# Will this change to a Trainium2 kernel pass its check?

The kernel runs 4 model parts in a row (lintf, samvit, mingru, tinystar) on the 8 cores of one Trainium2 chip. It is written with Tile and Bass and kept as a source tree under src/, which a build step joins into one file. The check builds it, runs it in the instruction-level simulator with the race detector on, and compares the outputs with a reference. The source before the change passes.

## The change

~~~diff
--- a/src/mingru/windows.py
+++ b/src/mingru/windows.py
@@ -26,5 +26,5 @@
     turned = bf16(p.bank[3])[:, 0 : 4 * N].rearrange("p (k r) -> p k r", k=4)
     piece = p.dve.after(m).tensor_copy(t("m.piece"), turned[:, :, 0 : C.SENT])
     low.free, twin.free, high.free, p.bank[3].free = y, s, c, piece
-    return piece
+    return piece, c
 
--- a/src/schedule.py
+++ b/src/schedule.py
@@ -69,9 +69,9 @@
             exchange.to_first(p, "y0", [(p.gathered["y0"], t("l.pair")[:, 1, :])], None)
             halves = exchange.scatter(p, "halves", t("s.halves"), t("s.part"), part, "R (m S j) c -> S (R m j) c", m=4, j=4)
             p.stream.through("m.gate", after=halves.here)
-        with p.section("mingru"):
+        with p.section("mingru_tinystar"):
             p.act.engine.preload_act_table(FN.Silu)
-            piece = m_windows.stage(p, None)
+            piece, y1 = m_windows.stage(p, None)
             pieces = exchange.gather(p, "pieces", t("m.pieces"), t("m.piece").rearrange("p k r -> p (k r)"), piece)
             p.stream.through("m.up", after=pieces.here)
             ready = ahead(p)
@@ -82,12 +82,11 @@
             p.stream.through("m.down", after=trail.here)
             m_mlp.early(p)
             warm.spin(p, 1, 10)
-            m_mlp.stage(p, trail)
-        with p.section("tinystar"):
+            y2 = m_mlp.stage(p, trail)
             t_query.prepare(p)
             p.stream.through("t.vn")
-            q, k, v = t_query.stage(p)
-            exchange.to_first(p, "y1y2", [(p.gathered["y1"], t("m.y1")), (p.gathered["y2"], t("m.y2"))], None)
+            q, k, v = t_query.stage(p, y2)
+            exchange.to_first(p, "y1y2", [(p.gathered["y1"], t("m.y1")), (p.gathered["y2"], t("m.y2"))], [y1, y2])
             mT = t_attend.stage(p, q, k, v)
             h2 = t_mlp.project(p, mT)
             h2s = exchange.gather(p, "h2s", t("t.h2s"), t("t.h2T").rearrange("p k r -> p (k r)"), h2)
--- a/src/tinystar/query.py
+++ b/src/tinystar/query.py
@@ -27,19 +27,19 @@
         lane = p.pe.after(mark, p.bank[bank].free)
         m = (lane if n == 5 else lane.quiet).transpose(dst[:, n * B : n * B + B], xn[:, s], p.t("ident")[:B, :B])
     return m, dst.rearrange("p (k r) -> p k r", k=6)
-def stage(p):
+def stage(p, y2):
     t, cols = p.t, p.t("t.cols")
     x = t("m.y2")[:B, :]
-    root = statistics(p, x, C.CHUNKS, t("stat"), t("mean"), t("root")[:, 0:1], C.EPS, None)
+    root = statistics(p, x, C.CHUNKS, t("stat"), t("mean"), t("root")[:, 0:1], C.EPS, y2)
     xn = centred(p, t("t.xn")[:, 0:512], x, t("mean"), t("root")[:, 0:1], root)
     m, src = turned(p, t("t.xn")[:, 0:512], REPEATED, 0, xn)
     hT = affine(p, t("t.hT"), src, C.TILES_A, C.GAIN_A, C.BIAS_A, m)
     p.bank[0].free = hT
-    p.doubled = p.dve.tensor_copy(t("t.wk")[:, :, 1, :], t("t.wk")[:, :, 0, :])
+    p.doubled = p.dve.after(p.stream.mark("t.wk")).tensor_copy(t("t.wk")[:, :, 1, :], t("t.wk")[:, :, 0, :])
     p.stream.through("t.down", after=hT)
     q, qb = None, p.bank[1]
     for j in range(6):
-        q = chain(p, qb.ap[:, j * B : j * B + B], cols_by(t("t.hT"), t("t.wq"), slice(j * 128, j * 128 + 128)), hT)
+        q = chain(p, qb.ap[:, j * B : j * B + B], cols_by(t("t.hT"), t("t.wq"), slice(j * 128, j * 128 + 128)), [hT, p.stream.mark("t.wq")])
     out = qb.ap[:, 0 : 6 * B].rearrange("p (k r) -> p k r", k=6)
     bias = cols[:, C.BIAS_Q : C.BIAS_Q + 6].rearrange("p (k a) -> p k a", a=1).to_broadcast([128, 6, B])
     q = p.dve.after(q).tensor_tensor(t("t.hf"), out, bias, ALU.add)
@@ -62,7 +62,7 @@
 def new_rows(p, hT):
     t, vb = p.t, p.bank[3]
     steps = rows_by(t("t.hT"), t("t.wv"), slice(0, 64)) + [bias_row(p, t("t.rows"), C.ROW_V, slice(0, 64), B)]
-    v = chain(p, vb.ap[:B, 0:64], steps, [hT, vb.free])
+    v = chain(p, vb.ap[:B, 0:64], steps, [hT, vb.free, p.stream.mark("t.wv")])
     vb.free = p.act.after(v).copy(t("t.vnew"), vb.ap[:B, 0:64])
     return vb.free
 def new_values(p, v):
~~~

## Review

The diff merges the sections "mingru" and "tinystar" in src/schedule.py into one named "mingru_tinystar" and passes y1, y2 and stream marks as explicit waits. This read of the schedule is to find out what surrounds the removed section boundary, which calls run in the merged body, and in what order the stream transfers are issued.

~~~text
$ cat -n src/schedule.py | sed -n '36,112p'
36	    t_query.ahead(p)
37	    p.dve.tensor_scalar(p.t("t.eighth"), p.t("t.rows")[0:2, :], 0.125, None, ALU.mult)
38	    return ready
39	def run(tc, ins, outs):
40	    with ExitStack() as stack, tc.manual_schedule():
41	        p = Program(tc, ins, outs, PLAN, stack)
42	        t, nc = p.t, p.nc
43	        p.stream.add(l_loads.batches(p))
44	        side = nc.vector.snap(nc.vector.partition_id() // 4)
45	        p.gathered = slots.gathered(p)
46	        with p.section("lintf"):
47	            p.stream.through("l.rows2")
48	            core = nc.sync.partition_id()
49	            fill(p, core)
50	            consts.make(p)
51	            nc.gpsimd.remote_dma_hostgen_rebase()
52	            k, mine = l_attend.stage(p)
53	            states = exchange.gather(p, "states", t("l.states"), t("l.mine").rearrange("p j f -> p (j f)"), mine)
54	            p.stream.through("s.rows", after=states.here)
55	            y = l_mlp.stage(p, l_mix.stage(p, k, states))
56	            warm.spin(p, 0, 10)
57	            rows = exchange.swap(p, "rows", t("l.pair")[:, 0, :], t("l.pair")[:, 1, :], y)
58	            p.stream.through("s.far", after=rows.here)
59	        with p.section("samvit"):
60	            s_attend.ahead(p)
61	            s_attend.prepare(p)
62	            qk, v = s_attend.stage(p, side)
63	            m_windows.prepare(p)
64	            mT = s_scores.stage(p, qk, v)
65	            heads = exchange.swap(p, "heads", t("s.other"), t("s.mT").rearrange("p j r -> p (j r)"), mT)
66	            p.stream.through("s.down1", after=heads.here)
67	            s_mlp.early(p, mT)
68	            part = s_mlp.stage(p, heads)
69	            exchange.to_first(p, "y0", [(p.gathered["y0"], t("l.pair")[:, 1, :])], None)
70	            halves = exchange.scatter(p, "halves", t("s.halves"), t("s.part"), part, "R (m S j) c -> S (R m j) c", m=4, j=4)
71	            p.stream.through("m.gate", after=halves.here)
72	        with p.section("mingru"):
73	            p.act.engine.preload_act_table(FN.Silu)
74	            piece = m_windows.stage(p, None)
75	            pieces = exchange.gather(p, "pieces", t("m.pieces"), t("m.piece").rearrange("p k r -> p (k r)"), piece)
76	            p.stream.through("m.up", after=pieces.here)
77	            ready = ahead(p)
78	            t_keys.turn(p, range(0, 12), (4, 5, 6, 7), t_keys.double(p))
79	            warm.spin(p, 1, 4)
80	            g = m_scan.stage(p, pieces, ready)
81	            trail = exchange.scatter(p, "trail", t("m.gT"), t("m.g"), g)
82	            p.stream.through("m.down", after=trail.here)
83	            m_mlp.early(p)
84	            warm.spin(p, 1, 10)
85	            m_mlp.stage(p, trail)
86	        with p.section("tinystar"):
87	            t_query.prepare(p)
88	            p.stream.through("t.vn")
89	            q, k, v = t_query.stage(p)
90	            exchange.to_first(p, "y1y2", [(p.gathered["y1"], t("m.y1")), (p.gathered["y2"], t("m.y2"))], None)
91	            mT = t_attend.stage(p, q, k, v)
92	            h2 = t_mlp.project(p, mT)
93	            h2s = exchange.gather(p, "h2s", t("t.h2s"), t("t.h2T").rearrange("p k r -> p (k r)"), h2)
94	            warm.spin(p, 6, 10)
95	            p.stream.hold(h2s.here)
96	        with tc.If(core == 0):
97	            outputs.by_rank(p, p.outs[0], p.gathered["y0"])
98	            outputs.by_fours(p, p.outs[1], p.gathered["y1"], 0, 16, 0)
99	            outputs.by_fours(p, p.outs[2], p.gathered["y2"], 7, 3, 0)
100	            outputs.by_fours(p, p.outs[2], p.gathered["y2"], 0, 7, 3)
101	        with p.section("tinystar_mlp"):
102	            shares = exchange.scatter(p, "shares", t("t.shares"), t("t.part"), t_mlp.stage(p, h2s), "R p (S c) -> S p R c")
103	            exchange.gather(p, "all", t("t.all"), t("t.y"), t_total.stage(p, shares))
104	        nc.scalar.dma_start(out=p.outs[3], in_=t("t.all").rearrange("p s c -> p (s c)"))
~~~

The schedule shows that the boundary removed at line 86 lay between m_mlp.stage and t_query.prepare, and that line 78 calls t_keys.turn before it. The call p.section comes from class Program; this read of src/common/program.py is to find what a section's end does to tiles, banks, semaphores and engines, and whether the name selects a plan.

~~~text
$ cat -n src/common/program.py | sed -n '1,75p'
1	from contextlib import contextmanager
2	from src.common.arena import Arena
3	from src.common.lanes import EPOCH, Lane
4	from src.common.stream import Stream
5	class Bank:
6	    def __init__(self, ap):
7	        self.ap, self.free = ap, None
8	class Program:
9	    def __init__(self, tc, ins, outs, plan, stack):
10	        self.tc, self.nc = tc, tc.nc
11	        nc = tc.nc
12	        self.ins = {k: v[tuple(slice(None) for _ in v.shape)] for k, v in ins.items()}
13	        self.outs = [v[:, :] for v in outs]
14	        engines = dict(pe=nc.tensor, act=nc.scalar, dve=nc.vector, pool=nc.gpsimd)
15	        self.lanes = {k: Lane(k, e, tc.alloc_semaphore("lane_" + k)) for k, e in engines.items()}
16	        self.pe, self.act, self.dve, self.pool = (self.lanes[k] for k in engines)
17	        self.arena = Arena(tc, plan, stack)
18	        self.pairs = self.arena.pairs
19	        self.bank = [Bank(self.pairs[i // 2][:, i % 2, :]) for i in range(8)]
20	        self.stream = Stream(self)
21	        self.entered = False
22	    def t(self, name):
23	        return self.arena.ap(name)
24	    @contextmanager
25	    def section(self, name):
26	        done = {}
27	        EPOCH[0] += 1
28	        with self.tc.tile_critical(name=name, done=done):
29	            for lane in self.lanes.values():
30	                lane.begin()
31	            for bank in self.bank:
32	                bank.free = None
33	            self.stream.begin()
34	            self.finished, self.foreign = {}, []
35	            yield
36	            self.stream.finish(done)
37	            for sem, count, ap in self.foreign:
38	                done.setdefault((sem, count), []).append(whole(ap))
39	            for lane in self.lanes.values():
40	                assert lane.covered, f"{name}: the last instructions of {lane.name} raise nothing"
41	                if lane.count:
42	                    late = [whole(a) for n, a in lane.touched.items() if n not in self.finished]
43	                    done.setdefault((lane.sem, lane.count), []).extend(late)
44	            for tensor, mark in self.finished.values():
45	                done.setdefault((mark.sem, mark.count), []).append(tensor)
46	    def finish(self, ap, mark):
47	        self.finished[ap.tensor.name] = (whole(ap), mark)
48	def whole(ap):
49	    t = ap.tensor
50	    return t[tuple(slice(None) for _ in t.shape)]
~~~

Program.section at lines 25-45 of src/common/program.py sets every bank.free to None, raises EPOCH, calls lane.begin and stream.begin, and lists touched tensors in done; no plan choice by name appears there. This read of src/common/lanes.py is to find what Lane.begin, after, quiet and the EPOCH check do with marks of an earlier section.

~~~text
$ cat -n src/common/lanes.py | sed -n '1,80p'
1	EPOCH = [0]
2	class Mark:
3	    def __init__(self, sem, count):
4	        self.sem, self.count, self.epoch = sem, count, EPOCH[0]
5	class Quiet:
6	    def __init__(self, lane):
7	        self.lane = lane
8	    def __getattr__(self, op):
9	        return lambda *args, **how: self.lane.issue(op, False, args, how)
10	class Lane:
11	    def __init__(self, name, engine, sem):
12	        self.name, self.engine, self.sem = name, engine, sem
13	        self.quiet = Quiet(self)
14	        self.begin()
15	    def begin(self):
16	        self.count, self.covered, self.seen, self.touched = 0, True, {}, {}
17	    def after(self, *marks):
18	        for m in marks:
19	            if isinstance(m, (list, tuple)):
20	                self.after(*m)
21	            elif m is not None and m.epoch == EPOCH[0] and self.seen.get(id(m.sem), 0) < m.count:
22	                self.engine.wait_ge(m.sem, m.count)
23	                self.seen[id(m.sem)] = m.count
24	        return self
25	    def issue(self, op, marked, args, how):
26	        for a in (*args, *how.values()):
27	            tensor = getattr(a, "tensor", None)
28	            if tensor is not None and tensor.name not in self.touched:
29	                self.touched[tensor.name] = a
30	        inst = getattr(self.engine, op)(*args, **how)
31	        self.covered = marked
32	        if not marked:
33	            return None
34	        inst.then_inc(self.sem, 1)
35	        self.count += 1
36	        return Mark(self.sem, self.count)
37	    def __getattr__(self, op):
38	        return lambda *args, **how: self.issue(op, True, args, how)
~~~

Lane.after at lines 17-24 of src/common/lanes.py emits a wait only for a mark of the current EPOCH, and no wait for an unmarked tile; after the merge the removed boundary no longer orders anything between the two bodies. This read of src/tinystar/query.py asks which tiles and banks prepare and stage use, and with which marks.

~~~text
$ cat -n src/tinystar/query.py | sed -n '1,80p'
1	from src.common.isa import ALU, FN
2	from src.common.mm import bias_col, bias_row, chain, cols_by, rows_by
3	from src.common.norm import centred, statistics
4	from src.common.turn import bf16
5	from src.common.vectors import JOINED, REPEATED, SIX, columns, hidden
6	from src.tinystar import config as C
7	B = C.SEQS
8	def ahead(p):
9	    t, pool = p.t, p.pool
10	    parts = [(t("t.wide"), JOINED), (t("t.wide"), SIX), (t("t.tall"), [slice(0, 128)]), (t("t.bias"), hidden(3))]
11	    columns(p, t("t.cols"), parts, 3, p.stream.mark("t.vec"), p.act)
12	    pool.tensor_copy(t("t.swap")[:, 0:64], t("ident")[:, 64:128])
13	    pool.tensor_copy(t("t.swap")[:, 64:128], t("ident")[:, 0:64])
14	    pool.after(p.stream.mark("t.vec")).tensor_copy(t("t.sel"), t("t.pick"))
15	def prepare(p):
16	    pool, t = p.pool, p.t
17	    p.act.engine.preload_act_table(FN.Exp)
18	    p.zeros = [pool.memset(t("t.qq"), 0.0), pool.memset(t("t.pr")[:, :, 1, 320:384], 0.0)]
19	def affine(p, out, src, tiles, gain, bias, mark):
20	    four = p.t("t.cols")[:, tiles : tiles + 24].rearrange("p (k v) -> p k v", v=4)
21	    column = lambda v: four[:, :, v : v + 1].to_broadcast([128, 6, B])
22	    m = p.dve.after(mark).tensor_tensor(p.t("t.hf"), src, column(gain), ALU.mult)
23	    return p.dve.after(m).tensor_tensor(out, p.t("t.hf"), column(bias), ALU.add)
24	def turned(p, xn, tiles, bank, mark):
25	    dst = bf16(p.bank[bank])[:, 0 : 6 * B]
26	    for n, s in enumerate(tiles):
27	        lane = p.pe.after(mark, p.bank[bank].free)
28	        m = (lane if n == 5 else lane.quiet).transpose(dst[:, n * B : n * B + B], xn[:, s], p.t("ident")[:B, :B])
29	    return m, dst.rearrange("p (k r) -> p k r", k=6)
30	def stage(p):
31	    t, cols = p.t, p.t("t.cols")
32	    x = t("m.y2")[:B, :]
33	    root = statistics(p, x, C.CHUNKS, t("stat"), t("mean"), t("root")[:, 0:1], C.EPS, None)
34	    xn = centred(p, t("t.xn")[:, 0:512], x, t("mean"), t("root")[:, 0:1], root)
35	    m, src = turned(p, t("t.xn")[:, 0:512], REPEATED, 0, xn)
36	    hT = affine(p, t("t.hT"), src, C.TILES_A, C.GAIN_A, C.BIAS_A, m)
37	    p.bank[0].free = hT
38	    p.doubled = p.dve.tensor_copy(t("t.wk")[:, :, 1, :], t("t.wk")[:, :, 0, :])
39	    p.stream.through("t.down", after=hT)
40	    q, qb = None, p.bank[1]
41	    for j in range(6):
42	        q = chain(p, qb.ap[:, j * B : j * B + B], cols_by(t("t.hT"), t("t.wq"), slice(j * 128, j * 128 + 128)), hT)
43	    out = qb.ap[:, 0 : 6 * B].rearrange("p (k r) -> p k r", k=6)
44	    bias = cols[:, C.BIAS_Q : C.BIAS_Q + 6].rearrange("p (k a) -> p k a", a=1).to_broadcast([128, 6, B])
45	    q = p.dve.after(q).tensor_tensor(t("t.hf"), out, bias, ALU.add)
46	    q = p.dve.after(q).tensor_scalar(t("t.qT"), t("t.hf"), C.SCALE, None, ALU.mult)
47	    s = chain(p, p.bank[0].ap[:, 0 : 6 * B], [(t("t.swap"), t("t.qT").rearrange("p k r -> p (k r)"))], [q, p.bank[0].free])
48	    swapped = p.bank[0].ap[:, 0 : 6 * B].rearrange("p (k r) -> p k r", k=6)
49	    marks = []
50	    for lo, even, odd in ((0, t("t.qT"), swapped), (64, swapped, t("t.qT"))):
51	        for first, src in ((0, even), (6, odd)):
52	            dst, part = t("t.qq")[lo : lo + 64, :, first : first + 6], src[lo : lo + 64, :, :].rearrange("p k r -> p r k")
53	            marks.append(p.act.after(s, p.zeros).copy(dst, part) if src is swapped else p.dve.after(s, p.zeros).tensor_copy(dst, part))
54	    p.bank[0].free = marks
55	    return marks, new_key(p, hT), new_rows(p, hT)
56	def new_key(p, hT):
57	    t, kb = p.t, p.bank[2]
58	    wk = t("t.wk").rearrange("p k a e -> p k (a e)")
59	    k = chain(p, kb.ap[:, 0:B], cols_by(t("t.hT"), wk, slice(0, 128)) + [bias_col(p, t("t.rows"), C.ROW_K, slice(0, 128), B)], [hT, p.doubled])
60	    kb.free = p.act.after(k).copy(t("t.kT")[64:128, :, 2, 64], kb.ap[64:128, 0:B])
61	    return kb.free
62	def new_rows(p, hT):
63	    t, vb = p.t, p.bank[3]
64	    steps = rows_by(t("t.hT"), t("t.wv"), slice(0, 64)) + [bias_row(p, t("t.rows"), C.ROW_V, slice(0, 64), B)]
65	    v = chain(p, vb.ap[:B, 0:64], steps, [hT, vb.free])
66	    vb.free = p.act.after(v).copy(t("t.vnew"), vb.ap[:B, 0:64])
67	    return vb.free
68	def new_values(p, v):
69	    t, marks = p.t, []
70	    for bank, seqs in ((0, range(0, 8)), (1, range(8, B))):
71	        for b in seqs:
72	            lane = p.pe.after(v, p.bank[bank].free)
73	            out = p.bank[bank].ap[64:65, (b % 8) * 64 : (b % 8) * 64 + 64]
74	            m = (lane if b == seqs[-1] else lane.quiet).matmul(out, t("ident")[:B, b : b + 1], t("t.vnew"), start=True, stop=True)
75	        marks.append((bank, seqs, m))
76	    return marks
77	def keep_values(p, part):
78	    bank, seqs, m = part
79	    src = p.bank[bank].ap[64:65, 0 : 64 * len(seqs)].rearrange("p (b e) -> p b e", e=64)
80	    dst = p.t("t.vn")[64:65, seqs[0] : seqs[-1] + 1, 5, :]
~~~

The lines show bank 1 (line 42) and bank 2 (line 59) written without bank.free, t.qq and t.pr zeroed at line 18 without a wait, and t.swap, t.cols and t.rows read without a mark. Open hazards: bytes shared with mingru tiles, those banks, those tables, and stream t.vn. Where does src/tinystar/plan.py place the t tiles?

~~~text
$ cat -n src/tinystar/plan.py | sed -n '1,70p'
1	from src.common.arena import pack
2	from src.common.isa import BF16, F32
3	FIRST, A, M, S = "l_attend", "t_attend", "t_mlp", "t_sum"
4	PLAN = [
5	    *pack("const", 4608, ("s_attend", S), [
6	        ("t.wide", (4, 768), BF16),
7	        ("t.cols", (128, 60), F32),
8	        ("t.tall", (6, 128), BF16),
9	        ("t.sel", (12, 96), BF16),
10	        ("t.swap", (128, 128), BF16),
11	    ]),
12	    *pack("const", 15616, (FIRST, S), [
13	        ("t.bias", (1, 384), BF16),
14	        ("t.rows", (4, 768), BF16),
15	        ("t.eighth", (2, 768), BF16),
16	        ("t.pick", (12, 96), F32),
17	    ]),
18	    *pack("w4", 0, (FIRST, A), [
19	        ("t.kn", (128, 12, 6, 64), BF16),
20	        ("t.vn", (128, 12, 6, 64), BF16),
21	        ("t.kT", (128, 12, 3, 128), BF16),
22	    ]),
23	    *pack("w1", 36864, ("s_attend", A), [
24	        ("t.wq", (128, 6, 768), BF16),
25	        ("t.wk", (128, 6, 2, 64), BF16),
26	        ("t.wv", (128, 6, 64), BF16),
27	    ]),
28	    *pack("w2", 20480, ("m_scan", S), [
29	        ("t.wo", (128, 6, 768), BF16),
30	        ("t.up", (128, 6, 384), BF16),
31	        ("t.down", (128, 3, 768), BF16),
32	    ]),
33	    *pack("act", 2048, (A, S), [
34	        ("t.xn", (12, 768), BF16),
35	        ("t.hT", (128, 6, 12), BF16),
36	        ("t.hf", (128, 6, 12), F32),
37	        ("t.qT", (128, 6, 12), BF16),
38	        ("t.qq", (128, 12, 32), BF16),
39	        ("t.yT", (128, 6, 12), BF16),
40	        ("t.vnew", (12, 64), BF16),
41	        ("t.top", (128, 3), F32),
42	        ("t.tot", (128, 3, 2), F32),
43	        ("t.inv", (128, 3), F32),
44	        ("t.mix", (128, 3, 64), BF16),
45	        ("t.mT", (128, 6, 12), BF16),
46	        ("t.h2T", (128, 6, 12), BF16),
47	        ("t.x1", (12, 768), BF16),
48	        ("t.hid", (128, 3, 96), BF16),
49	    ]),
50	    *pack("w2", 0, (A, S), [
51	        ("t.pr", (128, 3, 2, 384), BF16),
52	        ("t.prT", (128, 3, 6, 128), BF16),
53	    ]),
54	    *pack("w2", 9216, (M, S), [
55	        ("t.part", (96, 768), BF16),
56	        ("t.y", (96, 96), BF16),
57	        ("t.sum", (96, 96), F32),
58	    ]),
59	]
~~~

The plan puts t.xn to t.hid in "act" from 2048 with phases t_attend to t_sum, and t.pr (3*2*384*2 = 4608 bytes) in "w2" from 0; t.kn, t.vn and t.kT sit in "w4". Whether mingru tiles lie there is still open. This read of src/common/arena.py asks how pack and ap turn phases and offsets into memory, and what waits a shared slot brings.

~~~text
$ cat -n src/common/arena.py | sed -n '1,80p'
1	from concourse import mybir
2	from src.common.isa import BF16, F32
3	STAGES = ("l_attend", "l_mlp", "s_attend", "s_mlp", "m_scan", "m_gates", "m_mlp", "t_attend", "t_mlp", "t_sum")
4	SIZES = {
5	    "const": 19968,
6	    "w1": 49152,
7	    "w2": 61440,
8	    "w3": 11264,
9	    "w4": 27648,
10	    "recv": 17664,
11	    "act": 22528,
12	}
13	START = {}
14	for _name, _size in SIZES.items():
15	    START[_name] = sum(SIZES[k] for k in START)
16	TOTAL = sum(SIZES.values())
17	WIDTH = {BF16: 2, F32: 4}
18	def pack(region, start, span, items):
19	    out, at = [], start
20	    for name, shape, dtype in items:
21	        free = WIDTH[dtype]
22	        for n in shape[1:]:
23	            free *= n
24	        out.append((name, START[region] + at, free, shape, dtype, (STAGES.index(span[0]), STAGES.index(span[1]))))
25	        at += (free + 31) // 32 * 32
26	    assert at <= SIZES[region], f"{region}: {at} bytes packed, {SIZES[region]} in the region"
27	    return out
28	def check(plan):
29	    assert len({p[0] for p in plan}) == len(plan), "two tensors of one name"
30	    for i, (a, at, n, _, _, span) in enumerate(plan):
31	        for b, bt, m, _, _, other in plan[:i]:
32	            if at < bt + m and bt < at + n and span[0] <= other[1] and other[0] <= span[1]:
33	                raise AssertionError(f"{a} and {b} share bytes in one stage")
34	class Arena:
35	    def __init__(self, tc, plan, stack):
36	        check(plan)
37	        nc = self.nc = tc.nc
38	        base = (nc.sbuf_base + 63) // 64 * 64
39	        pad = base - nc.sbuf_base
40	        stack.enter_context(nc.sbuf_tensor("arena", [128, TOTAL + pad], mybir.dt.uint8))
41	        self.plan = {p[0]: p for p in plan}
42	        self.base, self.placed = base, {}
43	        self.pairs = [stack.enter_context(nc.psum_tensor(f"pair{i}", [128, 2, 512], F32)) for i in range(4)]
44	    def ap(self, name):
45	        if name not in self.placed:
46	            _, at, _, shape, dtype, _ = self.plan[name]
47	            self.placed[name] = self.nc.alloc_sbuf_tensor_at(name, list(shape), dtype, offset=self.base + at)
48	        t = self.placed[name]
49	        return t[tuple(slice(None) for _ in shape_of(t))]
50	def shape_of(t):
51	    return t.shape
~~~

Arena.ap at lines 44-49 places fixed tensors at base plus offset and brings no wait; check compares byte ranges and stage spans, so the arena itself does not order a mingru tile under t.pr, t.xn or t.qq inside the merged section. This grep over src asks which mingru tiles and norm tiles are placed in "w2" near 0, in "act" from 2048, and in "w4".

~~~text
$ grep -rnE 'pack\(.*(m_|s_mlp)|\("m\.\w+", \(|\("(stat|mean|root)", \(' src
src/tinystar/plan.py:28:    *pack("w2", 20480, ("m_scan", S), [
src/common/slots.py:8:    ("m.pieces", (128, 8, 192), BF16),
src/common/slots.py:9:    ("m.gT", (128, 8, 40), BF16),
src/common/consts.py:8:    ("stat", (128, 2, 6), F32),
src/common/consts.py:9:    ("mean", (128, 2), F32),
src/common/consts.py:10:    ("root", (128, 4), F32),
src/mingru/plan.py:6:        ("m.vec", (2, 128), BF16),
src/mingru/plan.py:7:        ("m.cols", (128, 3), F32),
src/mingru/plan.py:8:        ("m.rows", (1, 512), BF16),
src/mingru/plan.py:9:        ("m.ga", (64, 512), BF16),
src/mingru/plan.py:10:        ("m.gm", (40, 512), BF16),
src/mingru/plan.py:11:        ("m.fold", (128, 64), BF16),
src/mingru/plan.py:12:        ("m.order", (64, 40), BF16),
src/mingru/plan.py:15:        ("m.wy", (128, 4, 128), BF16),
src/mingru/plan.py:16:        ("m.wu", (128, 4, 128), BF16),
src/mingru/plan.py:17:        ("m.wf", (128, 4, 128), BF16),
src/mingru/plan.py:18:        ("m.wo", (128, 8, 512), BF16),
src/mingru/plan.py:21:        ("m.gate", (128, 4, 1536), BF16),
src/mingru/plan.py:22:        ("m.up", (128, 4, 1536), BF16),
src/mingru/plan.py:23:        ("m.down", (128, 12, 512), BF16),
src/mingru/plan.py:25:    *pack("act", 0, (A, T), [("m.y1", (64, 768), BF16)]),
src/mingru/plan.py:27:        ("m.total", (64, 2), F32),
src/mingru/plan.py:28:        ("m.junk", (64, 512), BF16),
src/mingru/plan.py:29:        ("m.xn", (64, 512), BF16),
src/mingru/plan.py:30:        ("m.piece", (128, 4, 48), BF16),
src/mingru/plan.py:33:        ("m.th", (128, 320), F32),
src/mingru/plan.py:34:        ("m.keep", (128, 320), F32),
src/mingru/plan.py:35:        ("m.feed", (128, 320), F32),
src/mingru/plan.py:36:        ("m.trail", (128, 320), F32),
src/mingru/plan.py:37:        ("m.side", (128, 320), F32),
src/mingru/plan.py:38:        ("m.g", (128, 8, 40), BF16),
src/mingru/plan.py:41:        ("m.xn2", (40, 512), BF16),
src/mingru/plan.py:42:        ("m.h2T", (128, 4, 40), BF16),
src/mingru/plan.py:43:        ("m.sg", (128, 12, 40), F32),
src/mingru/plan.py:44:        ("m.hid", (128, 12, 40), BF16),
src/mingru/plan.py:45:        ("m.y2", (40, 512), BF16),
src/mingru/plan.py:46:        ("m.yT", (128, 4, 40), BF16),
~~~

The grep listed m.y1 in "act" at 0 and the mingru tile names, but the pack lines that give the starts of m.gate, m.down, m.hid and m.y2 carry phase variables and did not match. This read of src/mingru/plan.py asks for their regions, starts and phases, against t.pr in "w2" at 0 and t.xn to t.qq in "act" from 2048.

~~~text
$ cat -n src/mingru/plan.py | sed -n '1,60p'
1	from src.common.arena import pack
2	from src.common.isa import BF16, F32
3	FIRST, A, G, M, T = "l_attend", "m_scan", "m_gates", "m_mlp", "t_attend"
4	PLAN = [
5	    *pack("const", 1024, ("s_attend", M), [
6	        ("m.vec", (2, 128), BF16),
7	        ("m.cols", (128, 3), F32),
8	        ("m.rows", (1, 512), BF16),
9	        ("m.ga", (64, 512), BF16),
10	        ("m.gm", (40, 512), BF16),
11	        ("m.fold", (128, 64), BF16),
12	        ("m.order", (64, 40), BF16),
13	    ]),
14	    *pack("w3", 0, (FIRST, M), [
15	        ("m.wy", (128, 4, 128), BF16),
16	        ("m.wu", (128, 4, 128), BF16),
17	        ("m.wf", (128, 4, 128), BF16),
18	        ("m.wo", (128, 8, 512), BF16),
19	    ]),
20	    *pack("w1", 0, ("s_attend", M), [
21	        ("m.gate", (128, 4, 1536), BF16),
22	        ("m.up", (128, 4, 1536), BF16),
23	        ("m.down", (128, 12, 512), BF16),
24	    ]),
25	    *pack("act", 0, (A, T), [("m.y1", (64, 768), BF16)]),
26	    *pack("act", 2048, (A, M), [
27	        ("m.total", (64, 2), F32),
28	        ("m.junk", (64, 512), BF16),
29	        ("m.xn", (64, 512), BF16),
30	        ("m.piece", (128, 4, 48), BF16),
31	    ]),
32	    *pack("act", 5120, (A, M), [
33	        ("m.th", (128, 320), F32),
34	        ("m.keep", (128, 320), F32),
35	        ("m.feed", (128, 320), F32),
36	        ("m.trail", (128, 320), F32),
37	        ("m.side", (128, 320), F32),
38	        ("m.g", (128, 8, 40), BF16),
39	    ]),
40	    *pack("act", 12288, (A, T), [
41	        ("m.xn2", (40, 512), BF16),
42	        ("m.h2T", (128, 4, 40), BF16),
43	        ("m.sg", (128, 12, 40), F32),
44	        ("m.hid", (128, 12, 40), BF16),
45	        ("m.y2", (40, 512), BF16),
46	        ("m.yT", (128, 4, 40), BF16),
47	    ]),
48	]
~~~

The plan starts m.piece at m.xn's start plus length: "act" 2048+32+1024+1024 = 4128 to 4512, under t.qq at 2048+1536+160+288+160 = 4192, and weights m.gate to m.down end at w1 36864, where t.wq begins. This grep of src/mingru/mlp.py, called at line 85, asks what its stage returns as y2, and which engines write or read m.y2.

~~~text
$ grep -rnE '^.*$' src/mingru/mlp.py
1:from src.common.isa import ALU, FN
2:from src.common.mm import bias_row, chain
3:from src.common.norm import mean_square
4:from src.common.turn import bf16, turn
5:from src.common.thin import add_rows, turned_product
6:from src.common.vectors import FOUR
7:from src.common.warm import spin
8:from src.mingru import config as C
9:ALL = slice(0, 512)
10:RESIDUAL = 7
11:RING = ((1, 2), (3, 4), (5, 6))
12:def residual(p):
13:    return p.bank[RESIDUAL].ap[: C.ROWS, :]
14:def early(p):
15:    t = p.t
16:    chain(p, residual(p), [(t("m.order"), t("m.y1")[:, 0:512]), bias_row(p, t("m.rows"), 0, ALL, C.ROWS)], p.bank[RESIDUAL].free, part="first")
17:def onto(p, mark, bank):
18:    src, dst = p.bank[bank].ap[:, 0 : 4 * C.ROWS].rearrange("p (k r) -> p k r", k=4), p.t("m.yT")
19:    m = p.bank[bank].free = p.dve.after(mark).tensor_copy(dst, src)
20:    outs = [residual(p)[:, j * 128 : j * 128 + 128] for j in range(4)]
21:    return add_rows(p, outs, dst, m)
22:def stage(p, trail):
23:    t, rows = p.t, C.ROWS
24:    steps = [(r, t("m.gT")[:, r, :]) for r in range(8)]
25:    x1 = onto(p, turned_product(p, p.bank[2], t("m.wo"), steps, rows, 4, trail.there), 2)
26:    spin(p, 1, 6)
27:    root = t("root")[:, 0:1]
28:    m = mean_square(p, residual(p), t("m.xn2"), t("root")[:, 1:2], root, C.EPS, x1)
29:    xn = p.dve.after(m).scalar_tensor_tensor(t("m.xn2"), residual(p), root[:rows, :], t("m.gm"), ALU.mult, ALU.mult)
30:    (m,) = turn(p, t("m.xn2"), (0,), (FOUR,), xn)
31:    h2 = p.dve.after(m).tensor_copy(t("m.h2T"), bf16(p.bank[0])[:, 0 : 4 * rows].rearrange("p (k r) -> p k r", k=4))
32:    p.stream.through("t.wv", after=h2)
33:    hid = []
34:    for c, (gb, ub) in enumerate(RING):
35:        for b, w in ((gb, t("m.gate")), (ub, t("m.up"))):
36:            for n in range(4):
37:                j = 4 * c + n
38:                m = chain(p, p.bank[b].ap[:, n * rows : n * rows + rows], [(w[:, k, j * 128 : j * 128 + 128], t("m.h2T")[:, k, :]) for k in range(4)], [h2, p.stream.mark("m.gate", "m.up"), p.bank[b].free])
39:            if b == gb:
40:                view = lambda bank: bank.ap[:, 0 : 4 * rows].rearrange("p (n r) -> p n r", n=4)
(45 lines in all)
~~~

Lines 1-40 of src/mingru/mlp.py did not reach the return: 41-45 are missing. RING shows banks 1 to 6 are used there and line 38 waits on bank.free. This grep over src/mingru asks what mlp.stage returns, which mark c in windows.stage is, who writes m.y1 and m.y2, and who reads m.piece or runs on pool.

~~~text
$ grep -rnE 'm\.y1|m\.y2|return|\.free =|pool|m\.hid|m\.piece|m\.sg|p\.act|high|exchange' src/mingru
src/mingru/windows.py:9:    p.pool.tensor_tensor(t("m.fold"), ident[:, 0:64], ident[:, 64:128], ALU.add)
src/mingru/windows.py:10:    p.pool.tensor_copy(t("m.order")[:, 0 : C.CRIT], ident[:N, C.REST : C.ROWS])
src/mingru/windows.py:11:    p.pool.tensor_copy(t("m.order")[:, C.CRIT : C.ROWS], ident[:N, 0 : C.REST])
src/mingru/windows.py:14:    low, twin, high = p.bank[0], p.bank[1], p.bank[2]
src/mingru/windows.py:17:    c = chain(p, high.ap[:N, 0:256], [(fold, src[:, 512:768])], high.free)
src/mingru/windows.py:18:    y = p.dve.after(a).tensor_copy(t("m.y1")[:, 0:512], low.ap[:N, :])
src/mingru/windows.py:20:    s = p.act.after(b).activation(t("m.junk"), twin.ap[:N, :], FN.Square, accum_out=total)
src/mingru/windows.py:22:    s = p.pool.after(s).tensor_tensor(root, root, t("half")[:N, :], ALU.pow)
src/mingru/windows.py:23:    xn = p.dve.after(y, s).scalar_tensor_tensor(t("m.xn"), t("m.y1")[:, 0:512], root, t("m.ga"), ALU.mult, ALU.mult)
src/mingru/windows.py:24:    c = p.act.after(c).copy(t("m.y1")[:, 512:768], high.ap[:N, 0:256])
src/mingru/windows.py:27:    piece = p.dve.after(m).tensor_copy(t("m.piece"), turned[:, :, 0 : C.SENT])
src/mingru/windows.py:28:    low.free, twin.free, high.free, p.bank[3].free = y, s, c, piece
src/mingru/windows.py:29:    return piece
src/mingru/mlp.py:13:    return p.bank[RESIDUAL].ap[: C.ROWS, :]
src/mingru/mlp.py:16:    chain(p, residual(p), [(t("m.order"), t("m.y1")[:, 0:512]), bias_row(p, t("m.rows"), 0, ALL, C.ROWS)], p.bank[RESIDUAL].free, part="first")
src/mingru/mlp.py:19:    m = p.bank[bank].free = p.dve.after(mark).tensor_copy(dst, src)
src/mingru/mlp.py:21:    return add_rows(p, outs, dst, m)
src/mingru/mlp.py:41:                g = p.act.after(m).activation(t("m.sg")[:, 4 * c : 4 * c + 4, :], view(p.bank[gb]), FN.Silu)
src/mingru/mlp.py:42:        hid.append(p.dve.after(m, g).tensor_tensor(t("m.hid")[:, 4 * c : 4 * c + 4, :], view(p.bank[ub]), t("m.sg")[:, 4 * c : 4 * c + 4, :], ALU.mult))
src/mingru/mlp.py:43:    steps = [(t("m.hid")[:, j, :], t("m.down")[:, j, :], hid[j // 4], p.stream.mark("m.down")) for j in range(12)]
src/mingru/mlp.py:45:    return p.dve.after(m).tensor_copy(t("m.y2"), residual(p))
src/mingru/plan.py:25:    *pack("act", 0, (A, T), [("m.y1", (64, 768), BF16)]),
src/mingru/plan.py:30:        ("m.piece", (128, 4, 48), BF16),
src/mingru/plan.py:43:        ("m.sg", (128, 12, 40), F32),
src/mingru/plan.py:44:        ("m.hid", (128, 12, 40), BF16),
src/mingru/plan.py:45:        ("m.y2", (40, 512), BF16),
src/mingru/loads.py:16:    return own, [split("gate", "w_mgate"), split("up", "w_mup"), plain("down", "w_mdown")]
src/mingru/scan.py:7:    m = columns(p, t("m.cols")[:, 0:2], [(t("m.vec"), [slice(0, 128)])], 2, p.stream.mark("m.vec"), p.act)
src/mingru/scan.py:8:    return p.pool.after(m).tensor_scalar(t("m.cols")[:, 2:3], t("m.cols")[:, 1:2], C.SHIFT, 0.5, ALU.add, ALU.mult)
src/mingru/scan.py:12:    x = t("m.pieces").rearrange("p r (k m j) -> p k m r j", k=4, j=4)
src/mingru/scan.py:16:    a = p.act.after(mf, columns_ready).activation(th, f, FN.Tanh, bias=cols[:, 2:3], scale=0.5)
src/mingru/scan.py:18:    b = p.pool.after(a).tensor_scalar(feed, th, -0.5, 0.5, ALU.mult, ALU.add)
src/mingru/scan.py:20:    s = p.act.after(my).activation(side, y, FN.Silu)
src/mingru/scan.py:26:    return m
~~~

mlp.stage returns at line 45 the DVE write of m.y2; c at windows.py line 24 is the ACT write of m.y1 columns 512:768, columns 0:512 coming earlier from DVE at line 18. No m.piece reader besides the gather appears. This grep of src/common/exchange.py, after exchange.gather in schedule.py, asks what tells that m.piece has been sent, and which engine issues.

~~~text
$ grep -rnE '^.*$' src/common/exchange.py
1:from concourse.libnrt import CoreAddress, get_dma_mask_from_physical, logical_to_physical_core_id
2:from concourse.replica_groups import get_cc_xor_peer_info
3:from src.common.isa import GROUP
4:from src.common.lanes import Mark
5:CORES_PER_NODE = 128
6:TO_FIRST = 4 * 16 + 4 * 8
7:class Sent:
8:    def __init__(self, here, there):
9:        self.here, self.there = here, there
10:def _semaphores(p, name):
11:    return [p.tc.alloc_semaphore(f"{name}_{end}", fresh=True) for end in ("in", "out")]
12:def _track(p, arrived, n, dst, sent, m, src):
13:    p.foreign += [(arrived, n, dst), (sent, m, src)]
14:    return Sent(Mark(sent, m), Mark(arrived, n))
15:def flat(marks):
16:    if isinstance(marks, (list, tuple)):
17:        return [m for part in marks for m in flat(part)]
18:    return [] if marks is None else [marks]
19:def _broadcast(p, name, dst, src, ready, **how):
20:    arrived, sent = _semaphores(p, name)
21:    pool, last = p.nc.gpsimd, flat(ready)
22:    p.pool.after(last[:-1])
23:    if not p.entered:
24:        how["bir_kernel_barrier"], p.entered = GROUP, True
25:    trigger = pool.remote_dma_broadcast_einops(dst, src, remote_sem=arrived, local_sem=sent, **how)
26:    if last:
27:        trigger.wait_op(last[-1].sem, last[-1].count, "sem-ge")
28:    return _track(p, arrived, trigger.ins.remote_sem_inc(), dst, sent, pool.remote_dma_broadcast_local_sem_inc, src)
29:def gather(p, name, every, mine, ready):
30:    return _broadcast(p, name, every, mine, ready, repeat="R p f -> S p R f")
31:def scatter(p, name, out, mine, ready, pattern="R p S f -> S p R f", **sizes):
32:    return _broadcast(p, name, out, mine, ready, rearrange=pattern, sizes=sizes or None)
33:def swap(p, name, theirs, mine, ready):
34:    arrived, sent = _semaphores(p, name)
35:    pool = p.nc.gpsimd
36:    for arm in pool.switch_core_id(n=CORES_PER_NODE):
37:        peer = get_cc_xor_peer_info(arm.logical, 4)
38:        pool.wait_ge(ready.sem, ready.count)
39:        pool.remote_dma(theirs, mine, remote_sem=arrived, local_sem=sent, pid=peer.peer_pid, routing_id=peer.peer_routing_id, dma_engine_mask=peer.peer_dma_mask)
40:    n = bin(peer.peer_dma_mask).count("1")
(59 lines in all)
~~~

The sender's "sent" semaphore is pieces.here (lines 20-28), awaited by the stream at schedule.py line 76; a pool wait on pieces.here before t.qq is zeroed was not shown. This grep over src asks which waits pool takes in the norm helpers, how to_first treats a list, what issues the stream, and which t tiles readers in tinystar mark.

~~~text
$ grep -rnE 'stream\.mark\([^)]*"t\.|t\("t\.(wo|vn|pr)"\)|def to_first|(after|flat|wait_[a-z]+|wait_op)\(.*ready|p\.pool\.after|ALU\.pow|def (mark|through|hold|mean_square)|nc\.(sync|gpsimd)|"t\.wo"' src
src/tinystar/query.py:11:    columns(p, t("t.cols"), parts, 3, p.stream.mark("t.vec"), p.act)
src/tinystar/query.py:14:    pool.after(p.stream.mark("t.vec")).tensor_copy(t("t.sel"), t("t.pick"))
src/tinystar/query.py:18:    p.zeros = [pool.memset(t("t.qq"), 0.0), pool.memset(t("t.pr")[:, :, 1, 320:384], 0.0)]
src/tinystar/query.py:80:    dst = p.t("t.vn")[64:65, seqs[0] : seqs[-1] + 1, 5, :]
src/tinystar/query.py:81:    p.bank[bank].free = p.dve.after(m, p.stream.mark("t.vn")).tensor_copy(dst, src)
src/tinystar/mlp.py:12:    m = turned_product(p, p.bank[1], t("t.wo"), [(k, t("t.mT")[:, k, :]) for k in range(6)], B, 6, [mT, p.stream.mark("t.wo")], onto=True)
src/tinystar/mlp.py:28:    hid = up_gelu(p, t("t.hid"), x, t("t.up"), t("t.cols"), C.BIAS_UP, (0, 1, 2), h2s.there, [p.stream.mark("t.up")] * 3, per_bank=1)
src/tinystar/mlp.py:31:        steps = [(t("t.sel"), t("t.x1")[:, C.COLS[c]]), bias_row(p, t("t.eighth"), C.ROW_DOWN, C.COLS[c], C.TOTAL)] + [(t("t.hid")[:, j, :], t("t.down")[:, j, C.COLS[c]], hid[j], p.stream.mark("t.down")) for j in range(3)]
src/tinystar/plan.py:29:        ("t.wo", (128, 6, 768), BF16),
src/tinystar/loads.py:38:        Batch("t.vn", cache(p, core, "v", t("t.vn"))),
src/tinystar/attend.py:23:        m = p.act.after(top, p.zeros).activation(t("t.pr")[:, g, half, 0:n], pair[:, half, 0:n], FN.Exp, bias=t("t.top")[:, g : g + 1], accum_out=t("t.tot")[:, g, half : half + 1])
src/tinystar/attend.py:32:        k = (lane if j == 5 else lane.quiet).transpose(dst[:, j, :], t("t.pr")[:, g, j % 2, a : a + 128], t("ident"))
src/tinystar/attend.py:41:            lane = p.pe.after(m, p.stream.mark("t.vn"), v if j == 5 else None, p.bank[MIX].free)
src/tinystar/attend.py:43:            r = (lane if last else lane.quiet).matmul(out[rows, :], t("t.prT")[:n, g, j, rows], t("t.vn")[:n, b, j, :], start=j == 0, stop=j == 5)
src/tinystar/keys.py:8:            lane = p.pe.after(ready, bank.free)
src/schedule.py:48:            core = nc.sync.partition_id()
src/schedule.py:51:            nc.gpsimd.remote_dma_hostgen_rebase()
src/common/mm.py:4:        lane = p.pe.after(ready, marks)
src/common/turn.py:11:            lane = p.pe.after(ready, p.bank[b].free)
src/common/norm.py:6:        m = dve.after(ready).bn_stats(stat[:rows, i, :], part)
src/common/norm.py:9:    return p.pool.after(m).tensor_tensor(root[:rows, :], root[:rows, :], p.t("half")[:rows, :], ALU.pow)
src/common/norm.py:20:def mean_square(p, x, junk, total, root, eps, ready):
src/common/norm.py:22:    m = p.act.after(ready).activation(junk, x, FN.Square, accum_out=total[:rows, :])
src/common/norm.py:24:    return p.pool.after(m).tensor_tensor(root[:rows, :], root[:rows, :], p.t("half")[:rows, :], ALU.pow)
src/common/outputs.py:2:    p.nc.sync.dma_start(out=out.rearrange("(r p) f -> p r f", p=128), in_=gathered)
src/common/outputs.py:7:        p.nc.sync.dma_start(out=rows[first : first + count, j, :, :], in_=mine[at : at + count, j, :, :])
src/common/stream.py:19:    def through(self, name, after=None):
src/common/stream.py:26:    def hold(self, mark):
src/common/stream.py:28:            self.nc.sync.wait_ge(mark.sem, mark.count)
src/common/stream.py:40:        if engine is self.nc.sync:
src/common/stream.py:49:            self.nc.sync.wait_ge(oldest.sem, oldest.count)
src/common/stream.py:51:    def mark(self, *names):
src/common/vectors.py:32:        lane_ = p.pe.after(ready, p.ident_ready, p.bank[bank].free)
src/common/gelu.py:13:                lane = p.pe.after(ready, landed[g // per_bank], bank.free)
src/common/thin.py:5:            lane = p.pe.after(ready, marks, None if onto else bank.free)
src/common/exchange.py:21:    pool, last = p.nc.gpsimd, flat(ready)
src/common/exchange.py:22:    p.pool.after(last[:-1])
src/common/exchange.py:35:    pool = p.nc.gpsimd
src/common/exchange.py:38:        pool.wait_ge(ready.sem, ready.count)
src/common/exchange.py:42:def to_first(p, name, pieces, ready):
(47 lines in all)
~~~

The last grep answers in part: norm.py lines 22-24 put a pool wait inside mlp.stage before t.qq is zeroed, tinystar marks t.wo, t.up, t.down and t.vn, and the stream waits printed at stream.py 28 and 49 sit on nc.sync. It printed 40 of 47 lines, and the body of to_first stayed unseen. Open: to_first with a list, stream.py's counts, and m.piece's send. Does the check confirm a pass?

## Verdict

1. The change merges two sections. Before, program.py 25-45 ordered tiles through done at the boundary; lanes.py 17-24 now waits only for marks passed.
2. m.y2: mlp.py 45 returns the DVE copy, and statistics waits for it. For y1y2, y1 is the ACT copy (windows.py 24); columns 0:512 come from DVE (18), earlier on the engine that raises y2.
3. Banks 1 and 2 lack bank.free in query.py 42 and 59. Their last readers in mingru/mlp.py, lines 41-42, end in hid, which line 43 feeds to the steps before y2; hT follows y2. Closed.
4. Weights: t.wq, t.wk and t.wv gain marks; t.wo, t.up, t.down and t.vn have them (mlp.py 12, 28, 31; attend.py 41).
5. t.pr lies in w2 at 0, where mingru/plan.py places nothing.
6. Weightiest: pool zeroes t.qq (act 4192 to 4960) over m.piece (4128 to 4512), the source of a gather. Pool takes no wait on pieces.here. Its earlier pow (norm.py 24) follows x1, hence trail.there; other cores likely send trail only after receiving pieces, so the send has likely been read. This relies on order across cores, which the detector likely follows.
7. Open: to_first's handling of a list (exchange.py 42 on) and stream counts; both likely hold. The forecast is a pass.

Forecast: passes.

## The check

~~~text
tile_stack_lintf_samvit_mingru_tinystar.py: 46 modules, 1584 lines
Relative error of output 0 in the simulator: 2.730e-03
Relative error of output 1 in the simulator: 4.126e-03
Relative error of output 2 in the simulator: 5.162e-03
Relative error of output 3 in the simulator: 6.177e-03
1 passed
~~~

## What the pass rests on

The result is a pass with four outputs compared. The mark y2 given to statistics in query.py line 33 joins DVE's own write of m.y2 (mlp.py 45) to DVE's read, so what its removal decides turns on how the detector orders one engine with itself. This grep over docs asks what is said of accesses by the same engine.

~~~text
$ grep -rnE '[Ss]ame engine|[Ss]ame-engine|in order on|pipelin.*(race|semaphore)|race detector|RaceCondition' docs
(library or docs, not printed)
~~~

Beside the question on one engine's own order, the stream's marks that the change adds for t.wk, t.wq and t.wv are further candidates, and stream.py had been seen in single lines alone. This read of src/common/stream.py asks how mark finds a tile, which section's counts it uses, and which queue loads it.

~~~text
$ cat -n src/common/stream.py | sed -n '1,62p'
1	from src.common.isa import F32
2	from src.common.lanes import Mark
3	RING = 32
4	IN_FLIGHT = 4_000_000
5	LARGE = 60_000
6	class Batch:
7	    def __init__(self, name, loads, queue="sync"):
8	        self.name, self.loads, self.queue = name, loads, queue
9	class Stream:
10	    def __init__(self, program):
11	        self.nc = program.nc
12	        self.ring = [program.tc.alloc_semaphore(f"load{i}") for i in range(RING)]
13	        self.order, self.issued = [], 0
14	        self.begin()
15	    def begin(self):
16	        self.count, self.live, self.done, self.flying = [0] * RING, {}, [], []
17	    def add(self, batches):
18	        self.order += batches
19	    def through(self, name, after=None):
20	        self.hold(after)
21	        while True:
22	            batch = self.order.pop(0)
23	            self.issue(batch)
24	            if batch.name == name:
25	                return
26	    def hold(self, mark):
27	        if mark is not None:
28	            self.nc.sync.wait_ge(mark.sem, mark.count)
29	    def issue(self, batch):
30	        large = size_of(batch.loads[0][0]) >= LARGE
31	        groups = [[load] for load in batch.loads] if large else [batch.loads]
32	        self.live[batch.name] = [self.load(group, getattr(self.nc, batch.queue)) for group in groups]
33	    def load(self, loads, engine):
34	        slot = self.issued % RING
35	        self.issued += 1
36	        if self.count[slot]:
37	            engine.wait_ge(self.ring[slot], self.count[slot])
38	        self.count[slot] += 16 * len(loads)
39	        mark = Mark(self.ring[slot], self.count[slot])
40	        if engine is self.nc.sync:
41	            self.make_room(sum(size_of(dst) for dst, _ in loads), mark)
42	        for dst, src in loads:
43	            engine.dma_start(out=dst, in_=src).then_inc(self.ring[slot], 16)
44	        self.done += [(mark, dst) for dst, _ in loads]
45	        return mark
46	    def make_room(self, size, mark):
47	        while self.flying and sum(n for n, _ in self.flying) + size > IN_FLIGHT:
48	            _, oldest = self.flying.pop(0)
49	            self.nc.sync.wait_ge(oldest.sem, oldest.count)
50	        self.flying.append((size, mark))
51	    def mark(self, *names):
52	        return [self.live.get(n) for n in names]
53	    def finish(self, done):
54	        for mark, ap in self.done:
55	            t = ap.tensor
56	            done.setdefault((mark.sem, mark.count), []).append(t[tuple(slice(None) for _ in t.shape)])
57	def size_of(ap):
58	    n = 4 if ap.dtype == F32 else 2
59	    for k in ap.shape:
60	        n *= k
61	    return n
~~~

In stream.py lines 51-52 mark gives what issue has put into live since begin emptied it, so t.wk counts when issued in this section. This read of src/tinystar/loads.py asks where the t.wq, t.wk and t.wv batches stand in the order.

~~~text
$ cat -n src/tinystar/loads.py | sed -n '1,50p'
1	import numpy as np
2	from concourse import bass
3	from src.common.stream import Batch
4	from src.common.vectors import tall_loads, tiled, wide_loads
5	from src.tinystar import config as C
6	def cache(p, core, name, tile):
7	    src = p.ins[f"tinystar_{name}_past"].rearrange("(m s j) o n e -> m s j (o n) e", m=3, s=8)
8	    loads = []
9	    for m in range(3):
10	        mine = src[m, bass.ds(core, 1), :, :, :].rearrange("s j n e -> (s j) n e")
11	        rows = slice(4 * m, 4 * m + 4)
12	        for part, first, deep in ((tile[0:64, rows, :, :], 0, 6), (tile[64:128, rows, 0:5, :], 384, 5)):
13	            keys = mine[:, first : first + 64 * deep, :].rearrange("j (p t) e -> p j t e", t=deep)
14	            loads.append((part, keys))
15	    return loads
16	def selection():
17	    out = np.zeros((8, 12, 96), np.float32)
18	    for r in range(8):
19	        for i in range(12):
20	            out[r, i, 32 * (i // 4) + 4 * r + i % 4] = 1
21	    return out
22	def batches(p, core):
23	    i, t = (lambda n: p.ins["tinystar_" + n]), p.t
24	    split = lambda tile, src: list(zip((tile[:, 0:4], tile[:, 4:6]), tiled(i(src), joined=True)))
25	    plain = lambda name, src: Batch("t." + name, [(t("t." + name), i(src).rearrange("(k p) n -> p k n", p=128))])
26	    row = lambda n: i(n).rearrange("(a n) -> a n", a=1)
27	    table = p.nc.inline_tensor(selection(), name="row_selection")
28	    own = [
29	        Batch("t.vec", wide_loads([i(n) for n in C.WIDE], t("t.wide")) + tall_loads([i(n) for n in C.TALL], t("t.tall")) + wide_loads([i("b_up")], t("t.bias")) + [
30	            (t("t.rows")[0:1, :], row("b_o")),
31	            (t("t.rows")[1:2, :], row("b_down")),
32	            (t("t.rows")[2:3, 0:64], row("b_k")),
33	            (t("t.rows")[2:3, 64:128], row("b_k")),
34	            (t("t.rows")[3:4, 0:64], row("b_v")),
35	            (t("t.pick"), table[bass.ds(core, 1), :, :].rearrange("a i n -> (a i) n")),
36	        ]),
37	        Batch("t.kn", cache(p, core, "k", t("t.kn"))),
38	        Batch("t.vn", cache(p, core, "v", t("t.vn"))),
39	    ]
40	    first = [Batch("t.wq", split(t("t.wq"), "w_q")), Batch("t.wk", split(t("t.wk")[:, :, 0, :], "w_k")), Batch("t.wv", split(t("t.wv"), "w_v"))]
41	    return *own, first, [plain("wo", "w_o"), Batch("t.up", [(t("t.up"), tiled(i("w_up")))]), Batch("t.down", [(t("t.down"), tiled(i("w_down")))])]
~~~

The stream loads in the order of the p.stream.add calls; the one at schedule.py line 43 takes l_loads.batches. This grep over src/lintf asks in what order that list joins the batches, so that the section issuing t.wk, and any earlier wait on it, can be read off the through calls.

~~~text
$ grep -rnE 'batches|Batch\(|return|loads|order|\+' src/lintf/loads.py
2:from src.common.vectors import pieces, tiled, wide_loads
4:def batches(p):
5:    i, t = (lambda n: p.ins["lintf_" + n]), p.t
6:    w = lambda name, src: Batch("l." + name, [(t("l." + name), tiled(i(src)))])
7:    rows = wide_loads([i(n) for n in C.ROWS], t("l.rows"))
9:        Batch("l.x", [(t("l.x"), i("x"))]),
10:        Batch("l.wide_a", wide_loads([i(n) for n in C.WIDE_A], t("l.wide_a")), "scalar"),
11:        Batch("l.rows", rows[:3], "scalar"),
18:    ups = [Batch(f"l.up{k}", [(t("l.up")[:, k, :], up[:, k, :])]) for k in range(4)]
19:    vec = wide_loads([i(n) for n in C.WIDE_M], t("l.wide_m")) + wide_loads([i("b_mup")], t("l.bias"))
20:    out += [Batch("l.vec", vec), Batch("l.rows2", rows[3:]), *ups]
21:    out += [Batch(f"l.down{c}", pieces(t("l.down"), down, 8 * c, 8 * c + 8, 4)) for c in range(2)]
22:    return out
~~~

The loads of tinystar return the list first, holding t.wq, t.wk and t.wv in that order, before a last list with t.wo, t.up and t.down, and mlp.py line 32 issues through t.wv after h2; the list of src/lintf/loads.py covers its own batches alone, so the joined order was not shown. This read asks where fill in src/schedule.py, called at line 49, puts first relative to m.down.

~~~text
$ cat -n src/schedule.py | sed -n '14,40p'
14	from src.mingru import windows as m_windows
15	from src.samvit import attend as s_attend
16	from src.samvit import loads as s_loads
17	from src.samvit import mlp as s_mlp
18	from src.samvit import plan as s_plan
19	from src.samvit import scores as s_scores
20	from src.tinystar import attend as t_attend
21	from src.tinystar import keys as t_keys
22	from src.tinystar import loads as t_loads
23	from src.tinystar import mlp as t_mlp
24	from src.tinystar import plan as t_plan
25	from src.tinystar import query as t_query
26	from src.tinystar import total as t_total
27	PLAN = [*consts.PLAN, *slots.PLAN, *l_plan.PLAN, *s_plan.PLAN, *m_plan.PLAN, *t_plan.PLAN]
28	def fill(p, core):
29	    first, second = s_loads.batches(p, core)
30	    m_own, m_late = m_loads.batches(p)
31	    vec, kn, vn, t_first, t_late = t_loads.batches(p, core)
32	    for batches in (first, second, m_own[1:], [kn], m_own[:1], [vec], m_late, t_first, [vn], t_late):
33	        p.stream.add(batches)
34	def ahead(p):
35	    ready = m_scan.ahead(p)
36	    t_query.ahead(p)
37	    p.dve.tensor_scalar(p.t("t.eighth"), p.t("t.rows")[0:2, :], 0.125, None, ALU.mult)
38	    return ready
39	def run(tc, ins, outs):
40	    with ExitStack() as stack, tc.manual_schedule():
~~~

The list in fill at line 32 of src/schedule.py puts m_late, then t_first, then vn, so after the m.down call at line 82 mlp.py line 32 issues t.wq, t.wk and t.wv inside the merged section. Does the kernel fail when the DVE copy of t.wk in query.py line 38 loses its mark?

The mark of t.wk in query.py line 38 guards the DVE copy of half 0 of t.wk into half 1. Before the change, stream.finish listed that load's mark in done at the end of the section that issued it; in the merged section the load is issued after h2 by mlp.py line 32, and lanes.py emits a wait only for a passed mark. Through p.doubled the same wait also covers the PE read in new_key. Without it nothing that was read orders the DMA write before these reads, so the race detector should report the DMA write of t.wk against the DVE read.

~~~diff
--- a/src/tinystar/query.py
+++ b/src/tinystar/query.py
@@ -35,7 +35,7 @@
     m, src = turned(p, t("t.xn")[:, 0:512], REPEATED, 0, xn)
     hT = affine(p, t("t.hT"), src, C.TILES_A, C.GAIN_A, C.BIAS_A, m)
     p.bank[0].free = hT
-    p.doubled = p.dve.after(p.stream.mark("t.wk")).tensor_copy(t("t.wk")[:, :, 1, :], t("t.wk")[:, :, 0, :])
+    p.doubled = p.dve.tensor_copy(t("t.wk")[:, :, 1, :], t("t.wk")[:, :, 0, :])
     p.stream.through("t.down", after=hT)
     q, qb = None, p.bank[1]
     for j in range(6):
~~~

The build succeeds and the run stops with a data race, RaceCondition, between the DMA load of t.wk and the DVE copy; if the load has not landed, an uninitialized or conflicting read likely comes first.

~~~text
tile_stack_lintf_samvit_mingru_tinystar.py: 46 modules, 1584 lines
E   concourse.bass_interp.WorkerRaceCondition: Worker process crashed during simulation: 1 (exit code 1), 2 (exit code 1), 3 (exit code 1), 4 (exit code 1), 5 (exit code 1), 6 (exit code 1), 7 (exit code 1), 8 (exit code 1)
E   Worker 1 raised bass_rust.RaceCondition: Single-core race (core 0)
E   READ(timed_kernel/t.wk_159) without proper synchronization with prior op WRITE(timed_kernel/t.wk_159) that updates load2 to 80, but this READ only waited on load2 >= 64. The prior op is SDMA packets on HWDGE queue of SP (qSPDynamicHW) engines 0,1,2,3,4,5,6,7,8,9,10,11,12,13,14,15 (#90 on engine 0).
E   Prior Instruction I-2649 :  SP DMACopy wait:S[load2]>=64 out=[dt.bfloat16@timed_kernel/t.wk_159_set:[[768, 128], [128, 4], [1, 64]]] in=[dt.bfloat16@tinystar_w_k_set:[[64, 512], [1, 1], [1, 64]]] queue=qSPDynamicHW mode=Copy oob_is_err=True cce_op=AluOpType.bypass single_packet=False ant_dge_precooked=False  update:S[load2]+=16 layer=timed_kernel
E   Current Instruction I-2832 : DVE TensorCopy out=[dt.bfloat16@timed_kernel/t.wk_159_set+64:[[768, 128], [128, 6], [1, 64]]] in=[dt.bfloat16@timed_kernel/t.wk_159_set:[[768, 128], [128, 6], [1, 64]]]  update:S[lane_dve]++1 layer=timed_kernel
E   Prior WRITE AP: PhysicalAccessPattern(ap=[[768, 128], [128, 4], [1, 64]], offset=0, dtype=dt.bfloat16, dynamic_ap_info=None, memref='timed_kernel/t.wk_159', memsetref='timed_kernel/t.wk_159_set', shape_register=None, bass_ap=None)
E   Current READ AP: PhysicalAccessPattern(ap=[[768, 128], [128, 6], [1, 64]], offset=0, dtype=dt.bfloat16, dynamic_ap_info=None, memref='timed_kernel/t.wk_159', memsetref='timed_kernel/t.wk_159_set', shape_register=None, bass_ap=None)
E   Shadow view of prior WRITE:1274
E   Shadow view of current READ:1331
E   Prior Instruction Traceback:
E     File "test_sim_stack_lintf_samvit_mingru_tinystar.py", line 1161, in test_tile_stack_lintf_samvit_mingru_tinystar
E       _rtest()
E     File "test_sim_stack_lintf_samvit_mingru_tinystar.py", line 867, in test_tile_stack_lintf_samvit_mingru_tinystar
E       _ret = tile_stack_lintf_samvit_mingru_tinystar_kernel(tc, ins, outs)
E     File "src/main.py:16, in tile_stack_lintf_samvit_mingru_tinystar_kernel
E       schedule__run(tc, ins, outs)
E     File "src/schedule.py:85, in schedule__run
E       y2 = mingru_mlp__stage(p, trail)
E     File "src/mingru/mlp.py:32, in mingru_mlp__stage
E       p.stream.through("t.wv", after=h2)
E     File "src/common/stream.py:23, in through
E       self.issue(batch)
E     File "src/common/stream.py:32, in issue
E       self.live[batch.name] = [self.load(group, getattr(self.nc, batch.queue)) for group in groups]
E     File "src/common/stream.py:43, in load
E       engine.dma_start(out=dst, in_=src).then_inc(self.ring[slot], 16)
E   Current Instruction Traceback:
E     File "test_sim_stack_lintf_samvit_mingru_tinystar.py", line 1161, in test_tile_stack_lintf_samvit_mingru_tinystar
E       _rtest()
E     File "test_sim_stack_lintf_samvit_mingru_tinystar.py", line 867, in test_tile_stack_lintf_samvit_mingru_tinystar
E       _ret = tile_stack_lintf_samvit_mingru_tinystar_kernel(tc, ins, outs)
E     File "src/main.py:16, in tile_stack_lintf_samvit_mingru_tinystar_kernel
E       schedule__run(tc, ins, outs)
E     File "src/schedule.py:88, in schedule__run
E       q, k, v = tinystar_query__stage(p, y2)
E     File "src/tinystar/query.py:38, in tinystar_query__stage
E       p.doubled = p.dve.tensor_copy(t("t.wk")[:, :, 1, :], t("t.wk")[:, :, 0, :])
E     File "src/common/lanes.py:38, in <lambda>
E       return lambda *args, **how: self.issue(op, True, args, how)
E     File "src/common/lanes.py:30, in issue
E       inst = getattr(self.engine, op)(*args, **how)
E   caused by RuntimeError: in instruction I-2832: OpDebugInfo(OpDebugInfoData { op_name: None, tensorizer_id: None, filename: Some("tile_stack_lintf_samvit_mingru_tinystar.py"), lineno: Some(94), bass_funcname: Some("common_lanes__Lane.issue"), kernel_name: Some("test_tile_stack_lintf_samvit_mingru_tinystar:timed_kernel"), 
E   (The other workers' errors are in this exception's `raised`, and on stderr.)
1 failed
~~~

## Why

In the merged section, src/mingru/mlp.py line 32 issues the load of t.wk on the SP queue, and src/tinystar/query.py line 38 copies t.wk on DVE with no section boundary between them. The changed kernel passes with the load's stream mark given to that copy. With that mark alone removed, worker 1 raised RaceCondition: the DVE read had waited on load2 only to 64, while the load's write raises it to 80. The runs do not isolate the marks y1, y2, t.wq and t.wv, nor what orders the zeroing of t.qq over m.piece.

Here the unmarked copy of t.wk held with a section boundary between load and copy, in the source before the change; inside one section it held with the load's own mark and failed without it.

Read before the verdict: src/schedule.py:36-112, src/common/program.py:1-75, src/common/lanes.py:1-80, src/tinystar/query.py:1-80, src/tinystar/plan.py:1-70, src/common/arena.py:1-80, src/mingru/plan.py:1-60.
